# Will this change to a Trainium2 kernel pass its check?

The kernel runs 3 model parts in a row (beit, qwen317, starcoder3) on the 8 cores of one Trainium2 chip. It is written with Tile and Bass and kept as a source tree under src/, which a build step joins into one file. The check builds it, runs it in the instruction-level simulator with the race detector on, and compares the outputs with a reference. The source before the change passes.

## The change

~~~diff
--- a/src/qwen317/gate_up.py
+++ b/src/qwen317/gate_up.py
@@ -9,10 +9,9 @@
 def emit(k, j, half, g, w):
     groups.begin(k, g)
     k.pe.wait_ge(k.s["uf"], w + 1)
-    before = (lambda kt: [stream.need(k, load) for load in W_GU[kt // 4 * 6 : kt // 4 * 6 + 6]]) if j == 0 and half == 0 else None
-    ps, c = groups.pair(k, g), slice(half * HALF, half * HALF + HALF)
-    weights = (k["q_wg"], k["q_wu"])
-    groups.tokens(k, [ps[:, 0:HALF], ps[:, 512 : 512 + HALF]], lambda kt: k[f"qc{j}"][:, kt, :], lambda kt, n: weights[n][:, kt, c], KT, True, before)
+    before = (lambda kt: [stream.need(k, W_GU[half * 8 + kt // 4 * 2 + n]) for n in range(2)]) if j == 0 else None
+    ps, weights = groups.pair(k, g), (k[f"q_wg{half}"], k[f"q_wu{half}"])
+    groups.tokens(k, [ps[:, 0:HALF], ps[:, 512 : 512 + HALF]], lambda kt: k[f"qc{j}"][:, kt, :], lambda kt, n: weights[n][:, kt, :], KT, True, before)
     sem, value = groups.free(g)
     after(k.act.activation(out=k["qsil"][:, half, :], in_=ps[:, 0:HALF], func=ACTF.Silu), k.s["mm"], g + 1).then_inc(k.s[sem], 1)
     i = k.dve.tensor_tensor(out=k["qhid"][:, half, :], in0=ps[:, 512 : 512 + HALF], in1=k["qsil"][:, half, :], op=ALU.mult)
--- a/src/qwen317/plan.py
+++ b/src/qwen317/plan.py
@@ -14,7 +14,7 @@
 def place(k):
     arena.place(k, ATTEND, arena.WC, arena.WD)
     arena.place(k, [("q_wqkv", (128, KT, 512), BF), ("q_wo", (128, HEADS, 2048), BF)], arena.WB, arena.WC)
-    arena.place(k, [("q_wg", (128, KT, HID), BF), ("q_wu", (128, KT, HID), BF)], arena.WD, arena.OWN)
+    arena.place(k, [(f"q_w{n}{half}", (128, KT, HALF), BF) for half in range(2) for n in "gu"], arena.WD, arena.OWN)
     arena.place(k, [("q_wdn", (128, KH, 2048), BF)], arena.WB, arena.WC)
     at = arena.place(k, FFN, arena.LIVE + 8 * arena.KIB, arena.END)
     arena.place(k, [("qsil", (128, 2, HALF), BF)], at, arena.END)
@@ -28,10 +28,13 @@
         out += stream.blocks(k["q_wqkv"][:, :, at : at + w], weight(k, name), KT, step, w)
     return out + stream.blocks(k["q_wo"], weight(k, "o"), HEADS, HEADS, D, 512)
 def loads_ffn(k, guards):
-    gate, up = (stream.blocks(k[dst], weight(k, name), KT, 4, HID) for dst, name in (("q_wg", "gate"), ("q_wu", "up")))
-    both = [x for n in range(0, len(gate), 3) for x in gate[n : n + 3] + up[n : n + 3]]
+    both = []
+    for half in range(2):
+        c = slice(half * HALF, half * HALF + HALF)
+        gate, up = (stream.blocks(k[f"q_w{n}{half}"], weight(k, name)[:, :, c], KT, 4, HALF, HALF) for n, name in (("g", "gate"), ("u", "up")))
+        both += [x for pair in zip(gate, up) for x in pair]
     return stream.guarded(both + stream.blocks(k["q_wdn"], weight(k, "down"), KH, KH, D), guards)
 def weight(k, name):
     return k.ins["qwen317_w_" + name].rearrange("(k p) n -> p k n", p=128)
-W_QKV, W_O, W_GU, W_DN, W_END = range(12, 20), range(20, 24), range(24, 48), range(48, 56), 56
+W_QKV, W_O, W_GU, W_DN, W_END = range(12, 20), range(20, 24), range(24, 40), range(40, 48), 48
 
--- a/src/schedule.py
+++ b/src/schedule.py
@@ -28,10 +28,10 @@
     k.pool.sem_inc(k.s["d." + name], 1)
 def body(k):
     first = setup.first_loads(k)
-    first = stream.issue(k, first, beit.loads(k)[4:] + qwen.loads(k), 4)
+    first = stream.issue(k, first, beit.loads(k)[4:] + qwen.loads(k), 6)
     setup.later_loads(k)
-    first = stream.issue(k, first, qwen.loads_ffn(k, {0: [("a.op", 5), ("x.q1", 16)], 24: [("mm", 17), ("x.qf1", 16)]}), 3)
-    stream.issue(k, first, star.loads(k, {0: [("mm", 22)], 18: [("mm", 26), ("x.s3g1", 16)]}), 3)
+    first = stream.issue(k, first, qwen.loads_ffn(k, {0: [("a.op", 5), ("x.q1", 16)], 16: [("mm", 17), ("x.qf1", 16)]}), 4)
+    stream.issue(k, first, star.loads(k, {0: [("mm", 23)], 26: [("mm", 26)]}), 5)
     consts.emit(k)
     beit_qkv(k)
     tables.emit(k)
@@ -175,15 +175,15 @@
     gate_up.emit(k, 0, 0, 18, 6)
     up.emit(k, 4, 19, 7)
     gate_up.rows(k, 1)
-    gate_up.emit(k, 0, 1, 20, 6)
+    gate_up.emit(k, 1, 0, 20, 8)
     up.turn_hidden(k, 4, 19, 18)
     gate_up.turn_hidden(k, 0, 0, 18, 19)
     down.emit(k, 4, 21, 18, 13)
-    gate_up.emit(k, 1, 0, 22, 8)
-    gate_up.turn_hidden(k, 0, 1, 20, 20)
-    q_down.emit(k, 0, 0, 23, 20, 14)
-    q_down.emit(k, 0, 1, 24, 20, 15)
-    gate_up.turn_hidden(k, 1, 0, 22, 21)
+    gate_up.emit(k, 0, 1, 22, 6)
+    gate_up.turn_hidden(k, 1, 0, 20, 20)
+    gate_up.turn_hidden(k, 0, 1, 22, 21)
+    q_down.emit(k, 0, 0, 23, 21, 14)
+    q_down.emit(k, 0, 1, 24, 21, 15)
     for n in (2, 3):
         out.total(k, n, n + 6, False)
         out.collect(k, n, n + 6)
--- a/src/setup.py
+++ b/src/setup.py
@@ -22,6 +22,9 @@
 def first_loads(k):
     vectors.load_columns(k, k.act)
     vectors.load_rows(k, k.act, QKV_ROWS, "c.row")
+    vectors.load_head_gains(k, k.act)
+    tables.load(k, k.act)
+    vectors.load_gains(k, k.act, "beit", "c.vec")
     ln_in.load(k, k.sp, range(TILES))
     weights = beit.loads(k)
     first = stream.issue(k, 0, weights[0:3], 6)
@@ -30,13 +33,10 @@
         src = bass.AP(tensor=row, offset=head * 1279, ap=[[1, 128], [1, 1152]])
         k.sp.dma_start(out=k["pb"][:, head, :], in_=src).then_inc(k.s["c.pb"], 16)
     first = stream.issue(k, first, weights[3:4], 6)
-    vectors.load_gains(k, k.sp, "beit", "c.vec")
-    vectors.load_head_gains(k, k.sp)
-    tables.load(k, k.sp)
     ln_in.load_owned(k, k.sp)
-    vectors.load_rows(k, k.sp, [n for n, _ in vectors.ROWS if n not in QKV_ROWS], "c.row2")
     return first
 def later_loads(k):
+    vectors.load_rows(k, k.sp, [n for n, _ in vectors.ROWS if n not in QKV_ROWS], "c.row2")
     for layer in ("qwen317", "starcoder3"):
         vectors.load_gains(k, k.sp, layer, "c.vec2")
 QKV_ROWS = ("beit_b_q", "beit_b_k", "beit_b_v")
--- a/src/starcoder3/down.py
+++ b/src/starcoder3/down.py
@@ -9,7 +9,7 @@
     k.pe.wait_ge(k.s["tb"], v + 1)
     ps = groups.pair(k, g)
     groups.tokens(k, [ps[:, 0:512], ps[:, 512:1024]], lambda kt: k["qhidT"][:, j, kt, :],
-                  lambda kt, n: k["s_wdn"][:, kt, h * 1024 + n * 512 : h * 1024 + n * 512 + 512], KH)
+                  lambda kt, n: k[f"s_wdn{h}"][:, kt, n * 512 : n * 512 + 512], KH)
     sem, value = groups.free(g)
     parts.pack(k, ps, ("mm", g + 1), sem, q)
     parts.send(k, (sem, value + 2), q, k[f"ss{j}"][:, :, h * 128 : h * 128 + 128], f"x.s3s{j}h{h}")
--- a/src/starcoder3/plan.py
+++ b/src/starcoder3/plan.py
@@ -5,7 +5,7 @@
 def place(k):
     arena.place(k, [("s_wup0", (128, SPLIT, HID), BF)], arena.WA, arena.WB)
     arena.place(k, [("s_wup1", (128, KT - SPLIT, HID), BF)], arena.WC, arena.WD)
-    arena.place(k, [("s_wdn", (128, 6, 3072), BF)], arena.WD, arena.OWN)
+    arena.place(k, [(f"s_wdn{h}", (128, KH, 1024), BF) for h in range(3)], arena.WD, arena.OWN)
     arena.place(k, [(f"sr{j}", (128, 8, 384), BF) for j in range(CHUNKS)], arena.AGX, arena.RSX)
     arena.place(k, [(f"ss{j}", (128, 8, 384), BF) for j in range(CHUNKS)], arena.RSX + 4 * arena.KIB, arena.PART)
     arena.place(k, [(f"sc{j}", (128, KT, 128), BF) for j in range(CHUNKS)], arena.LIVE, arena.LIVE + 12 * arena.KIB)
@@ -14,8 +14,9 @@
 def loads(k, guards):
     up, down = (k.ins["starcoder3_w_" + name].rearrange("(k p) n -> p k n", p=128) for name in ("up", "down"))
     head, tail = stream.blocks(k["s_wup0"], up[:, 0:SPLIT], SPLIT, 4, HID), stream.blocks(k["s_wup1"], up[:, SPLIT:KT], KT - SPLIT, 4, HID)
-    return stream.guarded(head + tail + stream.blocks(k["s_wdn"], down, KH, KH, D), guards)
+    thirds = [x for h in range(3) for x in stream.blocks(k[f"s_wdn{h}"], down[:, :, h * 1024 : h * 1024 + 1024], KH, KH, 1024)]
+    return stream.guarded(head + tail + thirds, guards)
 def up_rows(k, kt, c):
     return k["s_wup0"][:, kt, c] if kt < SPLIT else k["s_wup1"][:, kt - SPLIT, c]
-W_UP, W_DN = range(56, 74), range(74, 86)
+W_UP, W_DN = range(48, 66), range(66, 78)
 
~~~

## Review

The change splits the qwen317 gate and up weights and the starcoder3 down weights, reorders instructions in qwen_ffn and in src/setup.py, and alters load depths and guards. This read asks how src/schedule.py orders the loads, the guards and the units in its first lines.

~~~text
$ cat -n src/schedule.py | sed -n '1,80p'
1	from src import setup
2	from src.beit import down, ln_in, mid, mix, oproj, out, plan as beit, qkv, scores, up
3	from src.common import arena, consts, order, stream, vectors
4	from src.common.core import ACTF
5	from src.qwen317 import down as q_down, gate_up, ln_in as q_in, mid as q_mid, mix as q_mix, oproj as q_oproj, out as q_out
6	from src.qwen317 import plan as qwen, qkv as q_qkv, scores as q_scores, tables
7	from src.starcoder3 import down as s_down, ln_in as s_in, out as s_out, plan as star, up as s_up
8	def run(k):
9	    nc = k.nc
10	    with arena.slab(nc):
11	        setup.place(k)
12	        setup.semaphores(k)
13	        done = {}
14	        with k.tc.tile_critical(name="stack", done=done):
15	            body(k)
16	            order.finish(k, k.s["d.end"])
17	            for name in ("y0", "y1"):
18	                done[(k.s["d." + name], 1)] = [k.dram[name][:, :]]
19	            for j in range(2):
20	                done[(k.s[f"d.y2c{j}"], 1)] = [k[f"y2g{j}"][:]]
21	            done[(k.s["d.end"], 5)] = [t[:] for name, t in k.t.items() if not name.startswith("y2g")] + [p[:] for p in k.ps]
22	        for n, name in enumerate(("y0", "y1")):
23	            nc.sync.dma_start(out=k.outs[n][:, :], in_=k.dram[name][:, :], max_dma_last_dim=2048)
24	        for j in range(2):
25	            nc.sync.dma_start(out=k.outs[2][j * 128 : j * 128 + 128, :], in_=k[f"y2g{j}"][:])
26	def collected(k, name, far, pieces):
27	    k.pool.wait_ge(k.s[far], 16 * pieces)
28	    k.pool.sem_inc(k.s["d." + name], 1)
29	def body(k):
30	    first = setup.first_loads(k)
31	    first = stream.issue(k, first, beit.loads(k)[4:] + qwen.loads(k), 4)
32	    setup.later_loads(k)
33	    first = stream.issue(k, first, qwen.loads_ffn(k, {0: [("a.op", 5), ("x.q1", 16)], 24: [("mm", 17), ("x.qf1", 16)]}), 3)
34	    stream.issue(k, first, star.loads(k, {0: [("mm", 22)], 18: [("mm", 26), ("x.s3g1", 16)]}), 3)
35	    consts.emit(k)
36	    beit_qkv(k)
37	    tables.emit(k)
38	    mid.prepare(k)
39	    beit_attention(k)
40	    beit_ffn(k)
41	    qwen_attention(k)
42	    qwen_ffn(k)
43	    star_layer(k)
44	    collected(k, "y2c1", "x.y2c1", 3)
45	    for name, count in [("ys", 15), ("hs0", SENDS[0]), ("hs1", SENDS[1])] + [(f"ls{n}", 24 // 5 + (n < 24 % 5)) for n in range(5)]:
46	        k.pool.wait_ge(k.s[name], 16 * count)
47	SENDS = (5, 5)
48	def beit_qkv(k):
49	    k.pe.wait_ge(k.s["c.dve"], 1)
50	    consts.busy(k, 12, k.ps[2][:, 512:1024])
51	    consts.means(k)
52	    for i in range(3):
53	        ln_in.stats(k, i)
54	        ln_in.normalize(k, i)
55	    vectors.columns(k)
56	    ln_in.turn(k, 0)
57	    ln_in.biases(k)
58	    ln_in.stats(k, 3)
59	    for kt in range(8):
60	        ln_in.fold(k, kt)
61	    ln_in.copy_out(k, 0)
62	    ln_in.turn(k, 1)
63	    ln_in.copy_out(k, 1)
64	    qkv.matmul(k, 0)
65	    ln_in.normalize(k, 3)
66	    ln_in.stats(k, 4)
67	    ln_in.normalize(k, 4)
68	    ln_in.turn(k, 2)
69	    ln_in.copy_out(k, 2)
70	    qkv.matmul(k, 1)
71	    ln_in.turn(k, 3)
72	    ln_in.copy_out(k, 3)
73	    qkv.matmul(k, 2)
74	    ln_in.turn(k, 4)
75	    ln_in.copy_out(k, 4)
76	    qkv.matmul(k, 3)
77	    qkv.copy_out(k, 1)
78	    qkv.matmul(k, 4)
79	    qkv.copy_out(k, 0)
80	def beit_attention(k):
~~~

Those lines showed the order of the loads in body: beit and qwen317 weights, then setup.later_loads, then qwen.loads_ffn guarded at blocks 0 and 24, then star.loads guarded at 0 and 18. This read asks in which order the units of qwen_ffn and star_layer stand, since the change swaps units 20 and 22 there.

~~~text
$ cat -n src/schedule.py | sed -n '160,239p'
160	    q_mix.emit(k, 1, 17, 14)
161	    mid.mean(k, 3, 5)
162	    q_oproj.emit(k, 1, 0, 14, 15, 10)
163	    q_oproj.emit(k, 1, 1, 14, 16, 11)
164	    mid.gather(k, 3, 5, 2)
165	    down.emit(k, 3, 17, 13, 12)
166	    q_mid.total(k, 0, 6)
167	    q_mid.mean(k, 0, 6)
168	    q_mid.gather(k, 0, 6, 3)
169	    consts.table(k, ACTF.Silu)
170	    q_mid.total(k, 1, 7)
171	    q_mid.mean(k, 1, 7)
172	    q_mid.gather(k, 1, 7, 3)
173	    gate_up.rows(k, 0)
174	def qwen_ffn(k):
175	    gate_up.emit(k, 0, 0, 18, 6)
176	    up.emit(k, 4, 19, 7)
177	    gate_up.rows(k, 1)
178	    gate_up.emit(k, 0, 1, 20, 6)
179	    up.turn_hidden(k, 4, 19, 18)
180	    gate_up.turn_hidden(k, 0, 0, 18, 19)
181	    down.emit(k, 4, 21, 18, 13)
182	    gate_up.emit(k, 1, 0, 22, 8)
183	    gate_up.turn_hidden(k, 0, 1, 20, 20)
184	    q_down.emit(k, 0, 0, 23, 20, 14)
185	    q_down.emit(k, 0, 1, 24, 20, 15)
186	    gate_up.turn_hidden(k, 1, 0, 22, 21)
187	    for n in (2, 3):
188	        out.total(k, n, n + 6, False)
189	        out.collect(k, n, n + 6)
190	    gate_up.emit(k, 1, 1, 25, 8)
191	    q_out.total(k, 0, 10)
192	    s_in.stats(k, 0, 10)
193	    gate_up.turn_hidden(k, 1, 1, 25, 22)
194	    s_in.mean(k, 0, 10)
195	    q_down.emit(k, 1, 0, 26, 22, 16, range(0, 3))
196	    collected(k, "y0", "x.y0", 5)
197	    s_in.gather(k, 0, 10, 4)
198	    q_down.emit(k, 1, 0, 26, 22, 16, range(3, 6))
199	    q_down.emit(k, 1, 1, 27, 22, 17)
200	    q_out.collect(k, 0, 10)
201	def star_layer(k):
202	    q_out.total(k, 1, 11)
203	    s_in.stats(k, 1, 11)
204	    s_up.rows(k, 0)
205	    s_up.emit(k, 0, 28, 9, range(0, 8))
206	    s_in.mean(k, 1, 11)
207	    s_up.emit(k, 0, 28, 9, range(8, 16))
208	    s_in.gather(k, 1, 11, 4)
209	    q_out.collect(k, 1, 11)
210	    s_up.emit(k, 0, 28, 9, range(16, 24))
211	    s_up.rows(k, 1)
212	    s_up.emit(k, 1, 29, 10)
213	    s_up.turn_hidden(k, 0, 0, 28, 23)
214	    s_up.turn_hidden(k, 0, 1, 28, 24)
215	    for h in range(3):
216	        s_down.emit(k, 0, h, 30 + h, 24, 18 + h)
217	    s_up.turn_hidden(k, 1, 0, 29, 25)
218	    s_up.turn_hidden(k, 1, 1, 29, 26)
219	    collected(k, "y1", "x.y1", 4)
220	    s_down.emit(k, 1, 0, 33, 26, 21)
221	    s_down.emit(k, 1, 1, 34, 26, 22)
222	    for h in range(3):
223	        s_out.emit(k, 0, h, 12)
224	    s_down.emit(k, 1, 2, 35, 26, 23)
225	    collected(k, "y2c0", "x.y2c0", 3)
226	    for h in range(3):
227	        s_out.emit(k, 1, h, 13)
~~~

The lines so far showed that stream.issue takes a start index, a list and a count that the change raises from 4 to 6, 3 to 4 and 3 to 5. This read asks what src/common/stream.py does with these arguments and how need counts blocks.

~~~text
$ cat -n src/common/stream.py | sed -n '1,60p'
1	RING = 6
2	def alloc(k):
3	    for r in range(RING):
4	        k.s[f"w{r}"] = k.tc.alloc_semaphore(f"w{r}")
5	def issue(k, first, loads, depth):
6	    for n, (dst, src, guard) in enumerate(loads):
7	        load = first + n
8	        sem = k.s[f"w{load % RING}"]
9	        if load >= depth:
10	            k.sp.wait_ge(k.s[f"w{(load - depth) % RING}"], 16 * ((load - depth) // RING + 1))
11	        for name, value in guard or ():
12	            k.sp.wait_ge(k.s[name], value)
13	        k.sp.dma_start(out=dst, in_=src).then_inc(sem, 16)
14	    return first + len(loads)
15	def blocks(dst, src, kt, step, width, cut=256):
16	    return [(dst[:, a : a + step, c : min(c + cut, width)], src[:, a : a + step, c : min(c + cut, width)], None) for a in range(0, kt, step) for c in range(0, width, cut)]
17	def guarded(loads, guards):
18	    return [(dst, src, guards.get(n)) for n, (dst, src, _) in enumerate(loads)]
19	def need(k, load):
20	    k.pe.wait_ge(k.s[f"w{load % RING}"], 16 * (load // RING + 1))
~~~

The placements in the diff use arena bounds such as WD and OWN. This read asks what offsets src/common/arena.py gives to these bounds and how place lays tensors between them.

~~~text
$ cat -n src/common/arena.py | sed -n '1,60p'
1	from concourse import mybir
2	from src.common.core import BF, F32
3	KIB = 1024
4	CONST = 16512
5	WA = CONST + 17 * KIB
6	WB = WA + 24 * KIB
7	WC = WB + 24 * KIB
8	WD = WC + 12 * KIB
9	OWN = WD + 48 * KIB
10	AGX = OWN + 15 * KIB
11	RSX = AGX + 18 * KIB
12	PART = RSX + 16 * KIB
13	LIVE = PART + 10 * KIB
14	END = CONST + 207 * KIB + 512
15	def size(shape, dtype):
16	    n = 4 if dtype == F32 else 2
17	    for d in shape[1:]:
18	        n *= d
19	    return n
20	def place(k, table, at, limit):
21	    for name, shape, dtype in table:
22	        k.t[name] = k.nc.alloc_sbuf_tensor_at(name, list(shape), dtype, offset=at)
23	        at += -(-size(shape, dtype) // 32) * 32
24	        assert at <= limit, (name, at, limit)
25	    return at
26	def banks(k):
27	    k.ps = [k.nc.alloc_psum_tensor(f"pair{p}", [128, 1024], F32) for p in range(4)]
28	def turn_bank(k, n):
29	    return k.ps[3][:].bitcast(BF)[:, 0:n]
30	def own_bank(k, a, b):
31	    return k.ps[3][:, 512 + a : 512 + b]
32	def own_rows(k, a, b):
33	    return k.ps[3][:].bitcast(BF)[:, 1024 + a : 1024 + b]
34	def slab(nc):
35	    return nc.sbuf_tensor("arena", [128, END - CONST], mybir.dt.uint8)
~~~

stream.py showed RING 6, the wait on block load minus depth, and need on the PE; arena.py showed WD to OWN as 48 KiB. Three hazards stand: the depth change 6 to 4 at the block of loads_ffn, q_w and s_wdn bytes with guard mm 23, and qhid half 0 reused by unit 20. How does src/qwen317/gate_up.py write and read qsil and qhid?

~~~text
$ cat -n src/qwen317/gate_up.py | sed -n '1,50p'
1	from src.common import groups, stream, turn, unfold
2	from src.common.core import ACTF, ALU
3	from src.common.order import after
4	from src.qwen317.config import HALF, KT
5	from src.qwen317.plan import W_GU
6	def rows(k, j):
7	    k.dve.wait_ge(k.s["mm"], QKV_GROUP[j] + 1)
8	    unfold.emit(k, k[f"qc{j}"][:], k[f"qr{j}"][:], KT, f"x.qf{j}", 16)
9	def emit(k, j, half, g, w):
10	    groups.begin(k, g)
11	    k.pe.wait_ge(k.s["uf"], w + 1)
12	    before = (lambda kt: [stream.need(k, load) for load in W_GU[kt // 4 * 6 : kt // 4 * 6 + 6]]) if j == 0 and half == 0 else None
13	    ps, c = groups.pair(k, g), slice(half * HALF, half * HALF + HALF)
14	    weights = (k["q_wg"], k["q_wu"])
15	    groups.tokens(k, [ps[:, 0:HALF], ps[:, 512 : 512 + HALF]], lambda kt: k[f"qc{j}"][:, kt, :], lambda kt, n: weights[n][:, kt, c], KT, True, before)
16	    sem, value = groups.free(g)
17	    after(k.act.activation(out=k["qsil"][:, half, :], in_=ps[:, 0:HALF], func=ACTF.Silu), k.s["mm"], g + 1).then_inc(k.s[sem], 1)
18	    i = k.dve.tensor_tensor(out=k["qhid"][:, half, :], in0=ps[:, 512 : 512 + HALF], in1=k["qsil"][:, half, :], op=ALU.mult)
19	    after(i, k.s[sem], value + 1).then_inc(k.s[sem], 1)
20	def turn_hidden(k, j, half, g, v):
21	    sem, value = groups.free(g)
22	    k.pe.wait_ge(k.s[sem], value + 2)
23	    turn.emit(k, v, k["qhidT"][:, j, half * 3 : half * 3 + 3, :].rearrange("p b t -> p (b t)"), k["qhid"][:, half, :], 3)
24	QKV_GROUP = (6, 8)
~~~

gate_up.py lines 17 to 23 index qsil and qhid by half, not by j; so unit 20, now chunk 1 half 0, writes the bytes of unit 18 before turn_hidden of unit 18 stands on the PE. Whether that write is ordered against the read decides race or wrong values. What does src/common/turn.py wait for, and which engine copies?

~~~text
$ cat -n src/common/turn.py | sed -n '1,40p'
1	from src.common import arena
2	from src.common.order import after
3	def transposes(k, v, src, blocks):
4	    k.pe.wait_ge(k.s["tb"], v)
5	    out = arena.turn_bank(k, blocks * 128)
6	    for b in range(blocks):
7	        i = k.pe.transpose(out[:, b * 128 : b * 128 + 128], src[:, b * 128 : b * 128 + 128], k["ident"][:])
8	    i.then_inc(k.s["tp"], 1)
9	def copy_out(k, v, dst, blocks, act=False):
10	    out = arena.turn_bank(k, blocks * 128)
11	    i = k.act.copy(out=dst, in_=out) if act else k.dve.tensor_copy(out=dst, in_=out)
12	    after(i, k.s["tp"], v + 1).then_inc(k.s["tb"], 1)
13	def emit(k, v, dst, src, blocks):
14	    transposes(k, v, src, blocks)
15	    copy_out(k, v, dst, blocks)
~~~

The earlier lines showed that gate_up.emit waits through groups.begin, groups.free and groups.tokens, whose counts are not yet printed. This read asks which semaphores src/common/groups.py uses per unit, so that the order around units 18 to 22 can be worked out.

~~~text
$ cat -n src/common/groups.py | sed -n '1,60p'
1	from src.common.order import RING, after
2	USED = 7
3	def pair(k, g):
4	    return k.ps[g % 3]
5	def free(g):
6	    return RING[g % 3], 2 * (USED + g // 3)
7	def begin(k, g):
8	    sem, value = free(g)
9	    k.pe.wait_ge(k.s[sem], value)
10	def tokens(k, outs, lhs, rhs, kt, first=True, before=None, steps=None):
11	    for i in steps or range(kt):
12	        if before:
13	            before(i)
14	        for n, out in enumerate(outs):
15	            last = k.pe.matmul(out, lhs(i), rhs(i, n), start=first and i == 0, stop=i == kt - 1)
16	    if i == kt - 1:
17	        last.then_inc(k.s["mm"], 1)
18	def add_row(k, out, row):
19	    k.pe.matmul(out, k["ones"][:, 0:128], row, start=True, stop=False)
~~~

The earlier lines showed that schedule.py puts up.emit of unit 19 and up.turn_hidden with 18 among the gate_up units. This read asks which engines src/beit/up.py uses for them and what it waits for.

~~~text
$ cat -n src/beit/up.py | sed -n '1,50p'
1	from src.beit.config import HID, KH, KT, PLACE
2	from src.beit.plan import W_UP
3	from src.common import groups, stream, turn, unfold
4	from src.common.core import ACTF
5	from src.common.order import after
6	def begin(k, n, g, w):
7	    if n >= 2:
8	        k.dve.wait_ge(k.s["mm"], UP_GROUP[n - 2] + 1)
9	    (u, place), slot = PLACE[n], n % 2
10	    at = place * 128
11	    unfold.emit(k, k["fc"][:, slot], k[f"fr{u}"][:, :, at : at + 128], KT, f"x.g{u}", 16)
12	    groups.begin(k, g)
13	    out = groups.pair(k, g)[:, 0:HID]
14	    if n == 0:
15	        k.pe.wait_ge(k.s["c.row2"], 32)
16	    groups.add_row(k, out, k["row_beit_b_up"][:])
17	    k.pe.wait_ge(k.s["uf"], w + 1)
18	    half(k, n, g, 0)
19	def half(k, n, g, part):
20	    out, slot = groups.pair(k, g)[:, 0:HID], n % 2
21	    before = (lambda kt: [stream.need(k, W_UP[kt // 4 * 2 + c]) for c in range(2)]) if n == 0 else None
22	    groups.tokens(k, [out], lambda kt: k["fc"][:, slot, kt, :], lambda kt, _: k["b_wup"][:, kt, :], KT, False, before, range(part * 4, part * 4 + 4))
23	    if part == 0:
24	        return
25	    sem, _ = groups.free(g)
26	    after(k.act.activation(out=k["hid"][:, n % 2, :], in_=out, func=ACTF.Gelu_apprx_tanh), k.s["mm"], g + 1).then_inc(k.s[sem], 2)
27	def emit(k, n, g, w):
28	    begin(k, n, g, w)
29	    half(k, n, g, 1)
30	def turn_hidden(k, n, g, v):
31	    sem, value = groups.free(g)
32	    k.pe.wait_ge(k.s[sem], value + 2)
33	    turn.emit(k, v, k["hidT"][:, n % 2].rearrange("p b t -> p (b t)"), k["hid"][:, n % 2, :], KH)
34	UP_GROUP = (0, 2, 4, 5, 19)
~~~

turn.py lines 10 to 15 showed tb is raised by the DVE copy for up.turn_hidden, and groups.py showed one RING semaphore per unit modulo 3. The diff showed the q_w tiles but not the whole of src/qwen317/plan.py. This read asks where qsil and qhid are placed and whether a second buffer per chunk exists.

~~~text
$ cat -n src/qwen317/plan.py | sed -n '1,45p'
1	from src.common import arena, stream
2	from src.common.core import BF, F32
3	from src.qwen317.config import CHUNKS, D, HALF, HEADS, HID, KH, KT
4	TABLES = [("cos", (128, CHUNKS, 64), BF), ("sin", (128, CHUNKS, 64), BF), ("rot1", (128, CHUNKS, 384), BF), ("rot2", (128, CHUNKS, 384), BF)]
5	OWNED = [("qx2", (128, CHUNKS, 256), F32), ("y1", (128, CHUNKS, 256), BF)]
6	ATTEND = [
7	    ("qraw", (128, CHUNKS, 512), BF), ("qa", (128, CHUNKS, 384), BF), ("qb", (128, CHUNKS, 384), BF), ("qrow", (128, CHUNKS, 384), BF), ("qkT", (128, CHUNKS, 3, 128), BF),
8	    ("qpt", (128, 512), BF), ("qmixT", (128, 2, 256), BF),
9	    ("qsq", (128, 3, 128), BF), ("qsum", (128, CHUNKS, 2), F32), ("qrc", (128, CHUNKS, 2), F32), ("qss", (128, CHUNKS, 4), F32), ("qrs", (128, CHUNKS, 4), F32), ("qsc", (128, CHUNKS, 2), F32), ("qnm", (128, CHUNKS, 2), F32), ("qbi", (128, CHUNKS, 2), F32),
10	]
11	FFN = [("qc0", (128, KT, 128), BF), ("qc1", (128, KT, 128), BF), ("qhid", (128, 2, HALF), BF), ("qhidT", (128, 2, KH, 128), BF)]
12	SEMS = ("n.cs", "n.rot", "n.act", "n.dv", "n.pl", "n.ex", "n.pn")
13	FAR = ("x.q0", "x.q1", "x.qs0", "x.qs1", "x.qf0", "x.qf1", "x.y1")
14	def place(k):
15	    arena.place(k, ATTEND, arena.WC, arena.WD)
16	    arena.place(k, [("q_wqkv", (128, KT, 512), BF), ("q_wo", (128, HEADS, 2048), BF)], arena.WB, arena.WC)
17	    arena.place(k, [("q_wg", (128, KT, HID), BF), ("q_wu", (128, KT, HID), BF)], arena.WD, arena.OWN)
18	    arena.place(k, [("q_wdn", (128, KH, 2048), BF)], arena.WB, arena.WC)
19	    at = arena.place(k, FFN, arena.LIVE + 8 * arena.KIB, arena.END)
20	    arena.place(k, [("qsil", (128, 2, HALF), BF)], at, arena.END)
21	    arena.place(k, [("qp", (128, CHUNKS, HEADS, 256), BF)], arena.RSX + 14 * arena.KIB, arena.PART)
22	    arena.place(k, [(f"qr{j}", (128, 8, 256), BF) for j in range(CHUNKS)], arena.AGX + 10 * arena.KIB, arena.RSX)
23	    for j, at in ((0, 0), (1, 10)):
24	        arena.place(k, [(f"qs{j}", (128, 8, 256), BF)], arena.RSX + at * arena.KIB, arena.PART)
25	def loads(k):
26	    out = []
27	    for name, w, at, step in (("q", 256, 0, 4), ("k", 128, 256, 8), ("v", 128, 384, 8)):
28	        out += stream.blocks(k["q_wqkv"][:, :, at : at + w], weight(k, name), KT, step, w)
29	    return out + stream.blocks(k["q_wo"], weight(k, "o"), HEADS, HEADS, D, 512)
30	def loads_ffn(k, guards):
31	    gate, up = (stream.blocks(k[dst], weight(k, name), KT, 4, HID) for dst, name in (("q_wg", "gate"), ("q_wu", "up")))
32	    both = [x for n in range(0, len(gate), 3) for x in gate[n : n + 3] + up[n : n + 3]]
33	    return stream.guarded(both + stream.blocks(k["q_wdn"], weight(k, "down"), KH, KH, D), guards)
34	def weight(k, name):
35	    return k.ins["qwen317_w_" + name].rearrange("(k p) n -> p k n", p=128)
36	W_QKV, W_O, W_GU, W_DN, W_END = range(12, 20), range(20, 24), range(24, 48), range(48, 56), 56
~~~

The plan lines showed qhid and qsil as one tile each of two halves. The gate_up lines showed that unit 20 waits on uf at 9 before its matmuls, while qsil half 0 is rewritten by its activation. This read asks which engine unfold.emit uses, which decides whether unit 18's multiply precedes the qsil write of unit 20.

~~~text
$ cat -n src/common/unfold.py | sed -n '1,12p'
1	from src.common.core import CORES
2	from src.common.order import after
3	def emit(k, dst, every, blocks, recv, count):
4	    src = every.rearrange("p r (k t) -> p k r t", k=blocks)
5	    i = k.dve.tensor_copy(out=dst.rearrange("p k (r t) -> p k r t", r=CORES), in_=src)
6	    after(i, k.s[recv], count).then_inc(k.s["uf"], 1)
~~~

unfold.py lines 5 and 6 showed uf raised by a DVE copy, so unit 18's multiply precedes unit 20's activation. The earlier lines used KT, HID, HALF and KH without printing their values, and the 12 KiB size of each split tile depends on KT, HALF and KH. This search asks what the config files give.

~~~text
$ grep -rnE '^(KT|HID|HALF|KH|D|SPLIT|HEADS|CHUNKS|[A-Z, ]+) = ' src
src/main.py:3:EIGHT = ("core_a", "core_b", "hbm")
src/starcoder3/config.py:1:D, HID = 3072, 768
src/starcoder3/config.py:2:CHUNKS = 2
src/starcoder3/config.py:3:KT, KH = 24, 6
src/starcoder3/config.py:4:EPS = 1e-5
src/starcoder3/config.py:5:HALVES = (0, 1, 0)
src/starcoder3/config.py:6:HALF = 384
src/starcoder3/config.py:7:SPLIT = 16
src/starcoder3/plan.py:4:FAR = ("x.s3g0", "x.s3g1", "x.s3s0h0", "x.s3s0h1", "x.s3s0h2", "x.s3s1h0", "x.s3s1h1", "x.s3s1h2", "x.y2c0", "x.y2c1")
src/qwen317/config.py:1:D, DH, HEADS, HID = 2048, 128, 2, 768
src/qwen317/config.py:2:CHUNKS = 2
src/qwen317/config.py:3:KT, KH = 16, 6
src/qwen317/config.py:4:EPS = 1e-6
src/qwen317/config.py:5:SCALE = 0.088388348
src/qwen317/config.py:6:HALF = 384
src/qwen317/plan.py:4:TABLES = [("cos", (128, CHUNKS, 64), BF), ("sin", (128, CHUNKS, 64), BF), ("rot1", (128, CHUNKS, 384), BF), ("rot2", (128, CHUNKS, 384), BF)]
src/qwen317/plan.py:5:OWNED = [("qx2", (128, CHUNKS, 256), F32), ("y1", (128, CHUNKS, 256), BF)]
src/qwen317/plan.py:6:ATTEND = [
src/qwen317/plan.py:11:FFN = [("qc0", (128, KT, 128), BF), ("qc1", (128, KT, 128), BF), ("qhid", (128, 2, HALF), BF), ("qhidT", (128, 2, KH, 128), BF)]
src/qwen317/plan.py:12:SEMS = ("n.cs", "n.rot", "n.act", "n.dv", "n.pl", "n.ex", "n.pn")
src/qwen317/plan.py:13:FAR = ("x.q0", "x.q1", "x.qs0", "x.qs1", "x.qf0", "x.qf1", "x.y1")
src/qwen317/qkv.py:6:DV = 7
src/schedule.py:47:SENDS = (5, 5)
src/common/parts.py:4:TABLE = [("part", (128, PARTS, 1024), BF)]
src/common/arena.py:3:KIB = 1024
src/common/arena.py:4:CONST = 16512
src/common/arena.py:5:WA = CONST + 17 * KIB
src/common/arena.py:6:WB = WA + 24 * KIB
src/common/arena.py:7:WC = WB + 24 * KIB
src/common/arena.py:8:WD = WC + 12 * KIB
src/common/arena.py:9:OWN = WD + 48 * KIB
src/common/arena.py:10:AGX = OWN + 15 * KIB
src/common/arena.py:11:RSX = AGX + 18 * KIB
src/common/arena.py:12:PART = RSX + 16 * KIB
src/common/arena.py:13:LIVE = PART + 10 * KIB
src/common/arena.py:14:END = CONST + 207 * KIB + 512
src/common/groups.py:2:USED = 7
src/common/core.py:3:ALU = mybir.AluOpType
src/common/core.py:4:ACTF = mybir.ActivationFunctionType
src/common/core.py:5:AX = mybir.AxisListType
(86 lines in all)
~~~

The configs gave 12 KiB per split tile. The order of loads 18 and 19 against 24 and 25 stays open. Does the early rewrite of qhid half 0 decide the outcome?

## Verdict

1. The change splits weights, changes load depths and guards, and makes unit 20, which already stood before turn_hidden of unit 18, chunk 1, half 0 instead of chunk 0, half 1.
2. Bytes: each q_w tile is 16*384*2 and each s_wdn tile 6*1024*2, both 12288, so they coincide pairwise. Guard mm 23 follows units 18 and 20; mm 26 at block 18+8=26 follows units 22 and 25. PE order closes this.
3. Open: load 24 at depth 4 waits for load 20, while sp waited for loads up to 17 only. Loads 18 and 19 share w0 and w1 with 24 and 25.
4. Weightiest: qhid and qsil are indexed by half (gate_up.py 17-23). Before, unit 20 wrote half 1, and chunk 1 half 0 followed the transpose of unit 18. Now, on the DVE, unit 20's multiply precedes the copy of turn 18 (turn.py 11-12). PE turn 19, which reads qhid half 0 for unit 18, waits for tb 19, raised by that copy. The read is therefore ordered after the overwrite: no data race, but qhidT of chunk 0 half 0 receives chunk 1. qsil is safe, as uf 9 follows unit 18's multiply on the DVE. Result: wrong values.

Forecast: wrong values.

## The check

~~~text
tile_stack_beit_qwen317_starcoder3.py: 44 modules, 1307 lines
Relative error of output 0 in the simulator: 3.385e-03
Relative error of output 1 in the simulator: 2.601e-01
Relative error of output 2 in the simulator: 2.589e-01
E   AssertionError: relative error 2.601245e-01 > 2e-2 in output 1
E   assert 0.2601244838662089 < 0.02
1 failed
~~~

## Finding the cause

The run confirmed wrong values: output 1 is off by 2.601e-01 and output 2 by 2.589e-01, while output 0 stays at 3.385e-03. This read asks how the changed src/qwen317/gate_up.py now indexes qhid and qsil, so that a patch can match its lines.

~~~text
$ cat -n src/qwen317/gate_up.py | sed -n '1,24p'
1	from src.common import groups, stream, turn, unfold
2	from src.common.core import ACTF, ALU
3	from src.common.order import after
4	from src.qwen317.config import HALF, KT
5	from src.qwen317.plan import W_GU
6	def rows(k, j):
7	    k.dve.wait_ge(k.s["mm"], QKV_GROUP[j] + 1)
8	    unfold.emit(k, k[f"qc{j}"][:], k[f"qr{j}"][:], KT, f"x.qf{j}", 16)
9	def emit(k, j, half, g, w):
10	    groups.begin(k, g)
11	    k.pe.wait_ge(k.s["uf"], w + 1)
12	    before = (lambda kt: [stream.need(k, W_GU[half * 8 + kt // 4 * 2 + n]) for n in range(2)]) if j == 0 else None
13	    ps, weights = groups.pair(k, g), (k[f"q_wg{half}"], k[f"q_wu{half}"])
14	    groups.tokens(k, [ps[:, 0:HALF], ps[:, 512 : 512 + HALF]], lambda kt: k[f"qc{j}"][:, kt, :], lambda kt, n: weights[n][:, kt, :], KT, True, before)
15	    sem, value = groups.free(g)
16	    after(k.act.activation(out=k["qsil"][:, half, :], in_=ps[:, 0:HALF], func=ACTF.Silu), k.s["mm"], g + 1).then_inc(k.s[sem], 1)
17	    i = k.dve.tensor_tensor(out=k["qhid"][:, half, :], in0=ps[:, 512 : 512 + HALF], in1=k["qsil"][:, half, :], op=ALU.mult)
18	    after(i, k.s[sem], value + 1).then_inc(k.s[sem], 1)
19	def turn_hidden(k, j, half, g, v):
20	    sem, value = groups.free(g)
21	    k.pe.wait_ge(k.s[sem], value + 2)
22	    turn.emit(k, v, k["qhidT"][:, j, half * 3 : half * 3 + 3, :].rearrange("p b t -> p (b t)"), k["qhid"][:, half, :], 3)
23	QKV_GROUP = (6, 8)
~~~

The earlier lines showed the unit order before the change. This read asks for the order of emit and turn_hidden for units 18, 20, 22 and 25 in the changed src/schedule.py, so that reuse of each qhid slot can be checked against the PE order.

~~~text
$ cat -n src/schedule.py | sed -n '174,200p'
174	def qwen_ffn(k):
175	    gate_up.emit(k, 0, 0, 18, 6)
176	    up.emit(k, 4, 19, 7)
177	    gate_up.rows(k, 1)
178	    gate_up.emit(k, 1, 0, 20, 8)
179	    up.turn_hidden(k, 4, 19, 18)
180	    gate_up.turn_hidden(k, 0, 0, 18, 19)
181	    down.emit(k, 4, 21, 18, 13)
182	    gate_up.emit(k, 0, 1, 22, 6)
183	    gate_up.turn_hidden(k, 1, 0, 20, 20)
184	    gate_up.turn_hidden(k, 0, 1, 22, 21)
185	    q_down.emit(k, 0, 0, 23, 21, 14)
186	    q_down.emit(k, 0, 1, 24, 21, 15)
187	    for n in (2, 3):
188	        out.total(k, n, n + 6, False)
189	        out.collect(k, n, n + 6)
190	    gate_up.emit(k, 1, 1, 25, 8)
191	    q_out.total(k, 0, 10)
192	    s_in.stats(k, 0, 10)
193	    gate_up.turn_hidden(k, 1, 1, 25, 22)
194	    s_in.mean(k, 0, 10)
195	    q_down.emit(k, 1, 0, 26, 22, 16, range(0, 3))
196	    collected(k, "y0", "x.y0", 5)
197	    s_in.gather(k, 0, 10, 4)
198	    q_down.emit(k, 1, 0, 26, 22, 16, range(3, 6))
199	    q_down.emit(k, 1, 1, 27, 22, 17)
200	    q_out.collect(k, 0, 10)
~~~

The lines showed qhid still indexed by half at lines 17 and 22 of gate_up.py, and units 18, 20, 22, 25 at lines 175, 178, 182, 190 of schedule.py. With slot j, units 18 and 22 share slot 0 and units 20 and 25 share slot 1. Does indexing qhid by j restore outputs 1 and 2?

The message names output 1 at a relative error of 2.601e-01. The diff's line gate_up.emit(k, 1, 0, 20, 8), at schedule.py line 178, now stands before gate_up.turn_hidden(k, 0, 0, 18, 19) at line 180. In gate_up.py lines 17 and 22 qhid is indexed by half, so units 18 and 20 write one slot. On the DVE the multiply of unit 20 precedes the copy of turn 18, whose increment brings tb to 19; the PE transposes of turn 19 wait for that count, so they read chunk 1's product in place of chunk 0's. qhidT of chunk 0, half 0 is wrong, without a race. Indexed by j, unit 22 rewrites slot 0 only after mm 23, and unit 25 rewrites slot 1 only after mm 26; both counts follow the earlier transposes on the PE.

~~~diff
--- a/src/qwen317/gate_up.py
+++ b/src/qwen317/gate_up.py
@@ -14,11 +14,11 @@
     groups.tokens(k, [ps[:, 0:HALF], ps[:, 512 : 512 + HALF]], lambda kt: k[f"qc{j}"][:, kt, :], lambda kt, n: weights[n][:, kt, :], KT, True, before)
     sem, value = groups.free(g)
     after(k.act.activation(out=k["qsil"][:, half, :], in_=ps[:, 0:HALF], func=ACTF.Silu), k.s["mm"], g + 1).then_inc(k.s[sem], 1)
-    i = k.dve.tensor_tensor(out=k["qhid"][:, half, :], in0=ps[:, 512 : 512 + HALF], in1=k["qsil"][:, half, :], op=ALU.mult)
+    i = k.dve.tensor_tensor(out=k["qhid"][:, j, :], in0=ps[:, 512 : 512 + HALF], in1=k["qsil"][:, half, :], op=ALU.mult)
     after(i, k.s[sem], value + 1).then_inc(k.s[sem], 1)
 def turn_hidden(k, j, half, g, v):
     sem, value = groups.free(g)
     k.pe.wait_ge(k.s[sem], value + 2)
-    turn.emit(k, v, k["qhidT"][:, j, half * 3 : half * 3 + 3, :].rearrange("p b t -> p (b t)"), k["qhid"][:, half, :], 3)
+    turn.emit(k, v, k["qhidT"][:, j, half * 3 : half * 3 + 3, :].rearrange("p b t -> p (b t)"), k["qhid"][:, j, :], 3)
 QKV_GROUP = (6, 8)
 
~~~

The check likely passes: each transpose reads the product of its own unit, outputs 1 and 2 likely fall below 2e-2, and output 0 likely stays near 3.385e-03. No new race is expected, since each slot's rewrite follows its transpose through mm.

~~~text
tile_stack_beit_qwen317_starcoder3.py: 44 modules, 1307 lines
Relative error of output 0 in the simulator: 3.385e-03
Relative error of output 1 in the simulator: 4.868e-03
Relative error of output 2 in the simulator: 5.447e-03
1 passed
~~~

The fix was run again with one part left out at a time (lines of the changed kernel):
- src/qwen317/gate_up.py:17: needed; without it: E   concourse.bass_interp.WorkerRaceCondition: Worker process crashed during simulation: 1 (exit code 1), 2 (exit code 1), 3 (exit code 1), 4 (exit code 1), 5 (exit code 1), 6 (exit code 1), 7 (exit c
- src/qwen317/gate_up.py:22: needed; without it: E   concourse.bass_interp.WorkerRaceCondition: Worker process crashed during simulation: 1 (exit code 1), 2 (exit code 1), 3 (exit code 1), 4 (exit code 1), 5 (exit code 1), 6 (exit code 1), 7 (exit c

## Why

In src/schedule.py unit 20's gate_up.emit stood before unit 18's gate_up.turn_hidden already; the change makes it chunk 1, half 0 instead of chunk 0, half 1. As src/qwen317/gate_up.py indexes qhid by half, unit 20 overwrites unit 18's product. On the DVE, unit 20's multiply precedes the copy of turn 18, which raises tb to 19; the PE transposes of turn 19 wait for that count and read chunk 1's product as chunk 0's. The first run printed no race and an error of 2.601e-01 in output 1; with only qhid's index changed to j, the check passed with 4.868e-03 there. In the source before the change and in the version that passed, each gate_up.emit that rewrote a qhid slot stood after the turn_hidden of that slot's previous unit; in the version with wrong values, unit 20's stood before it.

Read before the verdict: src/schedule.py:1-80, src/schedule.py:160-239, src/common/stream.py:1-60, src/common/arena.py:1-60, src/qwen317/gate_up.py:1-50, src/common/turn.py:1-40, src/common/groups.py:1-60, src/beit/up.py:1-50, src/qwen317/plan.py:1-45, src/common/unfold.py:1-12.
